# Will this change to a Trainium2 kernel pass its check?

The kernel runs 3 model parts in a row (t5enc, olmod, granited) on the 8 cores of one Trainium2 chip. It is written with Tile and Bass and kept as a source tree under src/, which a build step joins into one file. The check builds it, runs it in the instruction-level simulator with the race detector on, and compares the outputs with a reference. The source before the change passes.

## The change

~~~diff
--- a/src/granited/stages.py
+++ b/src/granited/stages.py
@@ -3,14 +3,12 @@
 from src.granited.attention import new_values, project, rotate, scores, softmax, transpose_weights, weighted_values
 from src.granited.config import BATCH, KCH, LAYERS
 from src.granited.consts import build_constants, build_patterns, build_rotations, gain_tile, transpose_gains, zero_backgrounds
-from src.granited.inputs import load_small
 from src.granited.keys import ALL_BLOCKS, join_kv, key_blocks
 from src.granited.mlp import down, gather_hidden, hidden
 from src.granited.norm import scaled_input
 from src.granited.oproj import gather_mix, project_out
 from src.granited.residual import add_and_gather, finish, own_slice, transpose_input, transpose_own
 def prepare(k):
-    load_small(k)
     build_constants(k)
     build_patterns(k)
     zero_backgrounds(k, ("rot_q0", [P]), ("rot_q1", [P]), ("rot_k", [P]))
--- a/src/olmod/consts.py
+++ b/src/olmod/consts.py
@@ -47,8 +47,9 @@
         out=b[:, 4], in_=b[:, 4], compare_op=ALU.is_ge, fill=1.0, base=SG * GP, pattern=[[0, GP], [-1, SG]], channel_multiplier=-SG
     )
     k.perm_f = k.sb("perm_f", [P, NR, NT, GP], F32)
-    k.perm = k.sb("perm", [P, NR, NT, GP], BF16)
     by_row = k.ident_f[:].rearrange("p (t s i) -> p s t i", t=NT, s=4)[:, :NR]
     nc.gpsimd.tensor_copy(k.perm_f[:], by_row)
-    nc.gpsimd.tensor_copy(k.perm[:], by_row)
+def build_late_constants(k):
+    k.perm = k.sb("perm", [P, NR, NT, GP], BF16)
+    k.nc.vector.tensor_copy(k.perm[:], k.perm_f[:])
 
--- a/src/olmod/plan.py
+++ b/src/olmod/plan.py
@@ -38,11 +38,12 @@
     [(J.at + PAGE, J.end), Q.whole, H.whole],
     {
         "zeros": 1024, "ident_f": 512, "ones_f": 512, "row_b": 1536, "row_g": 1024, "kt_new": 3072, "v_new": 3072,
-        "mask_b": 1280, "qm": 768, "rot": 512, "perm_f": 384, "perm": 192, "mask_a": 64, "eps": 32, "cols": 32,
+        "mask_b": 1280, "qm": 768, "rot": 512, "perm": 192, "cols": 32,
     },
 )
+PLACES |= pack([(E.at + 3072 + 544, E.end)], {"perm_f": 384, "mask_a": 64, "eps": 32})
 PLACES |= pack(
-    [(O.at, O.at + 3072), (S.at, S.end - 1024), (E.at + 3072 + 544, E.end)],
+    [(O.at, O.at + 3072), (S.at, S.end - 1024)],
     {
         "xt": 1536, "sq": 384, "ss_mine": 384, "qkg": 768, "vn": 512, "ss_row": 32, "ss_junk": 384, "scales": 32, "mx": 32, "m": 32,
         "nb": 32, "sums": 32, "den": 32, "diag_den": 384, "rden": 384, "mixt": 192, "ss_a": 32, "r_a": 32, "diag": 96,
--- a/src/schedule.py
+++ b/src/schedule.py
@@ -27,10 +27,10 @@
     t5enc.open_attention(enc)
     t5enc.attend(enc)
     part = encoder_parts(enc)
-    first_loads = lambda: olmo.loads.until("k", behind=enc.last_mm)
     olmod.alloc_x(olmo)
-    t5enc.feed_forward(enc, olmo.xn, first_loads, lambda: columns_to_rows(enc.exchange, olmo.xn, part()))
+    t5enc.feed_forward(enc, olmo.xn, lambda: olmo.loads.take(behind=enc.last_mm), lambda: first_rows(enc, olmo, part))
     encoder_to_olmo(enc, olmo, part)
+    granited_inputs.load_small(gran)
     olmod.project(olmo)
     olmod.attend(olmo, part)
     granited.prepare(gran)
@@ -50,16 +50,19 @@
             t5enc_output.send_output(enc, n)
         return enc.yown[n]
     return part
+def first_rows(enc, olmo, part):
+    columns_to_rows(enc.exchange, olmo.xn, part())
+    olmod_inputs.load_rows(olmo)
+    olmod_consts.build_constants(olmo)
+    olmod_consts.build_attention_constants(olmo)
 def encoder_to_olmo(enc, olmo, part):
     olmod.alloc_landing(olmo)
     t5enc_output.open_outputs(enc, olmo.landing)
     olmo.loads.until("out")
     t5enc_output.send_output(enc, 0)
     part()
-    olmod_inputs.load_rows(olmo)
-    olmod_consts.build_constants(olmo)
     part()
-    olmod_consts.build_attention_constants(olmo)
+    olmod_consts.build_late_constants(olmo)
     enc.nc.scalar.preload_act_table_set("natural_log_exp_and_others")
     olmod.alloc_sends(olmo)
 def olmo_to_granite(enc, olmo, gran):
--- a/src/t5enc/stages.py
+++ b/src/t5enc/stages.py
@@ -119,20 +119,21 @@
     gate_up(k, 0, 2, (1,), third)
     ffn_hidden(k, 0, 2, *third)
     gate_up_whole(k, 0, 3)
+    beside()
     gate_up_whole(k, 0, 4)
+    beside()
     k.exchange.close()
     k.exchange.open([*k.hidall[1], landing], sends=FT + 1, stream="hid")
     last = ffn_banks(k, 0)
     ffn_matmuls(k, 1, 0, "g", last[0])
     rstd_chain(k, 1)
     ffn_matmuls(k, 1, 0, "u", last[1])
+    beside()
     rstd_spread(k, 1)
     ffn_hidden(k, 1, 0, *last)
     for j in range(1, FT):
         gate_up_whole(k, 1, j)
-        if j == 1:
+        if j == 2:
             first_rows()
-        if j == FT - 2:
-            beside()
     k.exchange.close()
 
~~~

## Review

The diff moves olmod constants earlier, moves perm_f, mask_a and eps to the E region, and splits the first loads. The question now is where each olmod tile is placed.

~~~text
$ cat -n src/olmod/plan.py | sed -n '1,80p'
1	from src.common.arena import pack, place, places
2	from src.common.spans import A, B, C, D, E, F, H, I, J, K, L, M, N, O, Q, S
3	from src.olmod.config import NG
4	PAGE = 4096
5	def _pages(span):
6	    return [span.at + PAGE * g for g in range(span.size // PAGE)]
7	_KEYS = _pages(L) + _pages(K) + _pages(D)
8	assert len(_KEYS) == NG
9	PLACES = {
10	    "wqkv": places(8192, I.at, N.at, M.at),
11	    "k": places(PAGE, *_KEYS),
12	    "v": places(PAGE, *_KEYS),
13	    "kt": place(F.at, PAGE, 6),
14	    "wo": place(I.at, 8192),
15	    "z_mine": place(I.at + PAGE, PAGE),
16	    "gate": places(8192, F.at, F.at + 16384, L.at, K.at),
17	    "up": places(8192, F.at + 8192, M.at, L.at + 8192, K.at + 8192),
18	    "down": place(A.at, 8192, 3),
19	    "down_f": place(B.at, PAGE),
20	    "down_q": place(B.at + PAGE, 2048, 2),
21	    "x1n": place(B.at + 2 * PAGE, PAGE),
22	    "res": place(B.at + 3 * PAGE, 2048),
23	    "sg": place(B.at + 4 * PAGE, PAGE),
24	    "xn": place(J.at, PAGE),
25	    "gains": place(S.end - 1024, 1024),
26	    "d_mine": place(E.at + 3072, 544),
27	    "e": place(N.at, 4352),
28	    "et": place(N.at + 4352, 3264),
29	    "x1t": place(N.at, 1536),
30	    "mt_all": place(N.at + 1536, 1536),
31	    "junk": place(N.at + 3072, 256, 2),
32	    "hidt": place(N.at + 3584, 384, 2),
33	}
34	PLACES |= pack(
35	    [C.whole], {"ss_all": 384, "a_all": 4096, "b_all": 4160, "z_all": 4096, "d_all": 2080, "a_mine": 512, "b_mine": 544, "ss_m": 32}
36	)
37	PLACES |= pack(
38	    [(J.at + PAGE, J.end), Q.whole, H.whole],
39	    {
40	        "zeros": 1024, "ident_f": 512, "ones_f": 512, "row_b": 1536, "row_g": 1024, "kt_new": 3072, "v_new": 3072,
41	        "mask_b": 1280, "qm": 768, "rot": 512, "perm_f": 384, "perm": 192, "mask_a": 64, "eps": 32, "cols": 32,
42	    },
43	)
44	PLACES |= pack(
45	    [(O.at, O.at + 3072), (S.at, S.end - 1024), (E.at + 3072 + 544, E.end)],
46	    {
47	        "xt": 1536, "sq": 384, "ss_mine": 384, "qkg": 768, "vn": 512, "ss_row": 32, "ss_junk": 384, "scales": 32, "mx": 32, "m": 32,
48	        "nb": 32, "sums": 32, "den": 32, "diag_den": 384, "rden": 384, "mixt": 192, "ss_a": 32, "r_a": 32, "diag": 96,
49	        "ss_parts": 32, "hid": (1024, 2),
50	    },
51	)
52	BANKS = {
53	    "tp": (7, 5, 6),
54	    "b": (0, 1, 2, 3, 4),
55	}
~~~

The diff shows olmod's build_constants and build_attention_constants moved into the encoder's feed-forward. The question here is which instructions build these constants and which tiles they read and write.

~~~text
$ cat -n src/olmod/consts.py | sed -n '1,60p'
1	from src.common.consts import filled, rotation, rows_to_all, rows_to_columns
2	from src.common.types import ALU, BF16, F32, P
3	from src.olmod.config import B, EPS, GP, HD, NEG, NG, NL, NR, NT, SG
4	def build_constants(k):
5	    nc = k.nc
6	    k.ident_f = k.sb("ident_f", [P, P], F32)
7	    nc.vector.tensor_copy(k.ident_f[:], k.const["ident"][:])
8	    k.ones_f = filled(k, "ones_f", [P, P], F32, 1.0)
9	    k.zeros = filled(k, "zeros", [P, 512], BF16, 0.0)
10	    k.eps = filled(k, "eps", [P, 1], F32, EPS)
11	def build_gains(k):
12	    nc = k.nc
13	    ps = k.ps("b", [B, 2, NL], F32)
14	    flat = lambda t: t[:].rearrange("b k n -> b (k n)")
15	    rows_to_all(nc, flat(ps), flat(k.row_g), k.const["ones"])
16	    k.gains = k.sb("gains", [B, 2, NL], BF16)
17	    nc.vector.tensor_copy(k.gains[:], ps[:])
18	def build_rotation(k):
19	    nc = k.nc
20	    nc.vector.tensor_scalar(k.row_b[:, 1, 64:128], k.row_b[:, 1, 64:128], -1.0, None, ALU.mult)
21	    ps = k.ps("b", [P, 6], F32)
22	    rows_to_columns(nc, ps, [k.row_b[:, i, :] for i in range(6)], k.const["ones"][0:1, 0:1])
23	    cols = k.sb("cols", [P, 6], F32)
24	    nc.vector.tensor_copy(cols[:], ps[:])
25	    k.gqk = cols[:, 2:6]
26	    k.rot = k.sb("rot", [P, P], F32)
27	    swaps = [(slice(lo, lo + 64), k.ident_f[:, 64 - lo : 128 - lo]) for lo in (0, 64)]
28	    rotation(nc, k.rot[:], k.ident_f[:], swaps, cols[:, 0:1], cols[:, 1:2])
29	def build_attention_constants(k):
30	    nc = k.nc
31	    zeroed = lambda name, shape: filled(k, name, shape, BF16, 0.0, nc.gpsimd)
32	    k.kt_new = zeroed("kt_new", [P, NG, GP, SG])
33	    k.qm = zeroed("qm", [P, NR, NT, 32])
34	    k.v_new = zeroed("v_new", [P, NG, HD])
35	    a = k.mask_a = filled(k, "mask_a", [P, NT, GP], BF16, NEG, nc.gpsimd)
36	    nc.gpsimd.affine_select(
37	        out=a[:], in_=a[:], compare_op=ALU.not_equal, fill=0.0, base=0, pattern=[[0, NT], [-1, GP]], channel_multiplier=1
38	    )
39	    nc.gpsimd.affine_select(
40	        out=a[:], in_=a[:], compare_op=ALU.is_ge, fill=0.0, base=GP, pattern=[[0, NT], [0, GP]], channel_multiplier=-1
41	    )
42	    b = k.mask_b = filled(k, "mask_b", [P, 5, GP, SG], BF16, 1.0, nc.gpsimd)
43	    nc.gpsimd.affine_select(
44	        out=b[:], in_=b[:], compare_op=ALU.is_equal, fill=0.0, base=0, pattern=[[0, 5], [-1, GP], [0, SG]], channel_multiplier=1
45	    )
46	    nc.gpsimd.affine_select(
47	        out=b[:, 4], in_=b[:, 4], compare_op=ALU.is_ge, fill=1.0, base=SG * GP, pattern=[[0, GP], [-1, SG]], channel_multiplier=-SG
48	    )
49	    k.perm_f = k.sb("perm_f", [P, NR, NT, GP], F32)
50	    k.perm = k.sb("perm", [P, NR, NT, GP], BF16)
51	    by_row = k.ident_f[:].rearrange("p (t s i) -> p s t i", t=NT, s=4)[:, :NR]
52	    nc.gpsimd.tensor_copy(k.perm_f[:], by_row)
53	    nc.gpsimd.tensor_copy(k.perm[:], by_row)
~~~

The plan names spans by letter. The question here is at which offset each span lies and how large it is.

~~~text
$ cat -n src/common/spans.py | sed -n '1,50p'
1	from dataclasses import dataclass
2	@dataclass(frozen=True)
3	class Span:
4	    at: int
5	    size: int
6	    @property
7	    def end(self):
8	        return self.at + self.size
9	    @property
10	    def whole(self):
11	        return self.at, self.end
12	_NEXT = [0]
13	def _span(size):
14	    at = _NEXT[0]
15	    _NEXT[0] += size
16	    return Span(at, size)
17	A = _span(24576)
18	B = _span(20480)
19	C = _span(16384)
20	D = _span(8192)
21	E = _span(4096)
22	F = _span(24576)
23	G = _span(12288)
24	H = _span(3072)
25	I = _span(8192)
26	J = _span(6144)
27	K = _span(24576)
28	L = _span(16384)
29	M = _span(12288)
30	N = _span(8192)
31	O = _span(6144)
32	Q = _span(10752)
33	S = _span(5984)
34	SHARED = _span(512)
35	SBUF_BYTES = 212832
36	assert _NEXT[0] == SBUF_BYTES, _NEXT
~~~

Three tiles move by the pack function. The question here is how pack and the arena place tiles.

~~~text
$ cat -n src/common/arena.py | sed -n '1,80p'
1	import math
2	from dataclasses import dataclass
3	import concourse.bass as bass
4	from src.common.spans import SHARED
5	from src.common.types import P, size_of
6	BANK_BYTES = 2048
7	BANKS = 8
8	@dataclass(frozen=True)
9	class Place:
10	    slots: tuple
11	    size: int
12	def place(at, size, slots=1):
13	    return Place(tuple(at + i * size for i in range(slots)), size)
14	def places(size, *at):
15	    return Place(at, size)
16	def pack(spans, sizes):
17	    spans, out = [list(s) for s in spans], {}
18	    for name, size in sizes.items():
19	        size, slots = size if isinstance(size, tuple) else (size, 1)
20	        size = -(-size // 32) * 32
21	        span = next((s for s in spans if s[1] - s[0] >= size * slots), None)
22	        assert span, f"no room for {name} ({size} x {slots}): {spans}"
23	        out[name] = place(span[0], size, slots)
24	        span[0] += size * slots
25	    return out
26	class Arena:
27	    def __init__(self, tc, stack):
28	        self.sbuf = stack.enter_context(tc.tile_pool(name="arena", bufs=1))
29	        self.psum = stack.enter_context(tc.tile_pool(name="banks", bufs=1, space=bass.MemoryType.PSUM))
30	        self.made = 0
31	    def _label(self, name):
32	        self.made += 1
33	        return f"{name}_{self.made}"
34	    def sbuf_tile(self, name, shape, dtype, at):
35	        label = self._label(name)
36	        return self.sbuf.tile(shape, dtype, name=label, tag=label, offset=at)
37	    def psum_tile(self, name, shape, dtype, bank):
38	        label = self._label(name)
39	        return self.psum.tile(shape, dtype, name=label, tag=label, offset=bank * BANK_BYTES)
40	class Plan:
41	    def __init__(self, prefix, places, banks):
42	        self.prefix, self.places, self.banks, self.turn = prefix, places, banks, {}
43	        for name, p in places.items():
44	            assert all(at % 32 == 0 and 0 <= at and at + p.size <= SHARED.at for at in p.slots), (prefix, name, p)
45	    def take(self, kind, name, slot, n):
46	        if slot is None:
47	            slot = self.turn[kind, name] = (self.turn.get((kind, name), -1) + 1) % n
48	        return slot % n
49	    def sb(self, arena, name, shape, dtype, slot=None, skip=0):
50	        where = self.places[name]
51	        size = math.prod(shape[1:]) * size_of(dtype)
52	        assert shape[0] <= P and skip + size <= where.size, f"{self.prefix}.{name}: {skip} + {size} bytes in {where}"
53	        at = where.slots[self.take("sb", name, slot, len(where.slots))] + skip
54	        return arena.sbuf_tile(f"{self.prefix}_{name}", shape, dtype, at)
55	    def ps(self, arena, name, shape, dtype, slot=None):
56	        ring = self.banks[name]
57	        size = math.prod(shape[1:]) * size_of(dtype)
58	        bank = ring[self.take("ps", name, slot, len(ring))]
59	        assert bank * BANK_BYTES + size <= BANKS * BANK_BYTES, f"{self.prefix}.{name}: bank {bank} + {size} bytes"
60	        return arena.psum_tile(f"{self.prefix}_ps_{name}", shape, dtype, bank)
~~~

The diff moves load_small before olmod's projection. The question here is which tiles load_small writes and through which queue.

~~~text
$ cat -n src/granited/inputs.py | sed -n '1,60p'
1	from src.common.stream import Load, LoadList, by_chunk, by_partition
2	from src.common.types import BF16, OWN, P
3	from src.granited.config import BATCHES, E, HID, KCH, LAYERS
4	def load_list(k):
5	    k.w, units = {}, []
6	    for l in range(LAYERS):
7	        names = [(_wq, l), (_wkv, l)] if l else [(_kc, 0), (_wkv, 0), (_wq, 0)]
8	        names += [(_vc, l), (_wo, l), *((_wgu, l, half, which) for half in range(2) for which in range(2))]
9	        names += [(_kc, l + 1)] if l + 1 < LAYERS else []
10	        units += names + [(_wd, l, a) for a in range(2)]
11	    units = [(f"layer {args[0]}", lambda unit=unit, args=args: unit(k, *args)) for unit, *args in units]
12	    return LoadList(k.stream, k.name, units, batches=BATCHES)
13	def _tile(k, key, place, shape, slot=0):
14	    if key not in k.w:
15	        k.w[key] = k.sb(place, [P, *shape], BF16, slot=slot)
16	    return k.w[key]
17	def _rows(k, name, l):
18	    return by_partition(k.ins[name][l], KCH)
19	def _wq(k, l):
20	    return [Load(_tile(k, ("wq", l), "wq", [KCH, 256], l), _rows(k, "w_q", l))]
21	def _wkv(k, l):
22	    return [Load(_tile(k, (name, l), name, [KCH, E]), _rows(k, "w_" + name[1], l)) for name in ("wk", "wv")]
23	def _kc(k, l):
24	    return [Load(_tile(k, ("kc", l), "kc", [64 * E], l), k.ins["k_past"][l].rearrange("b o (q s) e -> (b o q) (s e)", q=4))]
25	def _vc(k, l):
26	    src = k.ins["v_past"][l].rearrange("(b1 b2) o (p c) e -> (b2 o p) b1 (c e)", b2=2, c=4)
27	    return [Load(_tile(k, ("vc", l), "vc", [16, 4 * E]), src)]
28	def _wo(k, l):
29	    return [Load(_tile(k, ("wo", l), "wo", [KCH, OWN], l), by_chunk(k.ins["w_o"][l]))]
30	def _wgu(k, l, half, which):
31	    t = _tile(k, ("wgu", l, half), "wgu", [2, KCH // 2, HID], 2 * (l % 2) + half)
32	    rows = slice(half * KCH // 2, (half + 1) * KCH // 2)
33	    return [Load(t, _rows(k, ("w_gate", "w_up")[which], l)[:, rows, :], part=t[:, which])]
34	def _wd(k, l, a):
35	    t = _tile(k, ("wd", l, a), "wd", [KCH, OWN], 2 * (l % 2) + a)
36	    return [Load(t, k.ins["w_down"][l].rearrange("(a p c) n -> a p c n", a=2, c=KCH)[a])]
37	def load_small(k):
38	    k.gain_rows = k.sb("gain_rows", [2 * LAYERS, KCH * P], BF16)
39	    k.angles = k.sb("angles", [1, 2, 32], BF16)
40	    loads = [Load(k.angles, k.ins[name][:, :], part=k.angles[:, i, :]) for i, name in enumerate(("cos", "sin"))]
41	    for i, name in enumerate(("g_a", "g_m")):
42	        loads.append(Load(k.gain_rows, k.ins[name][:, :], part=k.gain_rows[LAYERS * i : LAYERS * (i + 1), :]))
43	    k.stream.small("granited_rows", loads, k.nc.scalar)
~~~

The question here is where the granited tiles are placed.

~~~text
$ cat -n src/granited/plan.py | sed -n '1,80p'
1	from src.common.arena import pack, place, places
2	from src.common.spans import A, B, C, D, E, F, G, H, I, J, K, L, M, N, O, Q, S
3	from src.granited.config import BATCH, KT_PITCH
4	PLACES = {
5	    "kc": places(8192, D.at, I.at),
6	    "wq": places(8192, K.at + 16384, K.at),
7	    "wo": places(8192, K.at + 8192, B.at + 8192),
8	    "wk": place(G.at, 2048),
9	    "wv": place(G.at + 2048, 2048),
10	    "vc": place(G.at + 4096, 8192),
11	    "wkv": place(M.at + 8192, 4096),
12	    "gain_rows": place(M.at + 8192, 4096),
13	    "gains": place(H.end - 192, 192),
14	    "gain_g_a": place(H.end - 1216, 1024),
15	    "own_half": place(H.end - 1280, 64),
16	    "angles_wide": place(H.end - 1792, 512),
17	    "wgu": places(16384, L.at, F.at, A.at, A.at + 16384),
18	    "wd": places(8192, F.at + 16384, M.at, C.at, C.at + 8192),
19	}
20	assert A.end == B.at
21	PLACES |= pack([(N.at, O.end)], {"mg": (1024, 2), "xm": (1024, 2), "hg": (2048, 2), "xa": (1024, 2), "out": 4096})
22	PLACES |= pack(
23	    [Q.whole, (B.at + 16384, B.end)],
24	    {
25	        "kt": 2 * BATCH * KT_PITCH, "rot_q0": 256, "rot_q1": 256, "rot_k": 256, "mask": 64, "ones_d": 256, "eps": 32, "angles": 128,
26	        "keep": 256, "swap": 256, "cos_sin": 32, "rot_full": 256, "rep_m": 256, "xt_in": 1024, "x_own": 512,
27	    },
28	)
29	PLACES |= pack(
30	    [J.whole, S.whole, E.whole, (H.at, H.end - 1280)],
31	    {
32	        "ptx": 4352, "gain_g_m": 1024, "xr": (256, 2), "qx": 2112, "xg": 1024, "qkv": 192, "vrep": 256, "p": 512, "vxp": 256,
33	        "mixn": 128, "hz": 512, "th": 512, "zu": 512, "hid": 256, "last": 128, "mix_send": (256, 2), "x_send": (128, 2),
34	        "h_send": (256, 2), "fin": 512, "diag": (128, 2), "dsum": (32, 2), "hi": (64, 2), "lo": (64, 2), "root": (128, 2),
35	        "rstd": (128, 2), "bias": (32, 2), "sums": (32, 2), "pn": (32, 2), "tot": (32, 2), "rinv": (32, 2), "pr": (32, 2), "hr": (32, 2),
36	    },
37	)
38	BANKS = {
39	    "s": (0,),
40	    "kt": (2, 3),
41	    "first": (5, 6),
42	    "mm": (4, 5, 6),
43	    "small": (7,),
44	}
~~~

The olmod pack fits without E (O and S hold it), and granited's angles lies in Q or B. A hazard is angles against olmod's Q tiles. Which sizes does the config file give?

~~~text
$ grep -rnE = src/granited/config.py
2:LAYERS = 3
3:BATCH = 32
4:KCH = D // P
5:GRP = 4
6:E = 64
7:HID = 512
8:KT_PITCH = 130
9:EPS = 1e-5
10:START, FREE, GATHERED = 4, 3, 5
11:BATCHES = (2, 3, 3, 4, 1, 3, 2, 4, 1, 1, 0, 0)
13:    columns, cache = (None, None, EVERY), (None, None, EVERY, None, None)
14:    names = ("w_q", "w_k", "w_v", "w_o", "w_gate", "w_up", "w_down")
~~~

granited kt is 2*32*130 = 8320, so angles lies at Q+9440 to Q+9568, while olmod mask_b lies at Q+8704 to Q+9984. The early constants must serve olmod. The question here is in which stages olmod reads them.

~~~text
$ cat -n src/olmod/stages.py | sed -n '1,80p'
1	from src.common.exchange import halves
2	from src.common.matmul import warm_pe
3	from src.common.types import BF16, CORES, F32, P
4	from src.olmod.attention import (
5	    denominators, keys_transpose, mix_to_rows, open_scores, scores, softmax, transpose_weights, weighted_values,
6	)
7	from src.olmod.config import B, DC, FH, HC, NG, NL, NR, NT, WARM_A, WARM_B, WARM_X, WARM_Z
8	from src.olmod.consts import build_gains, build_rotation
9	from src.olmod.mlp import down, finish_down, gate_up, silu_product, sum_partials, transpose_hidden
10	from src.olmod.oproj import first_residual, first_residual_rows, output_projection, residual_on_pe
11	from src.olmod.output import second_residual
12	from src.olmod.qkv import project_qk, project_v, rotate_qk, row_scales, transpose_x
13	from src.olmod.rows import ROW, ROWS2
14	def alloc_x(k):
15	    k.xn = k.sb("xn", [B, CORES, NL], BF16)
16	    k.x = k.xn[:].rearrange("b r n -> b (r n)")
17	def alloc_landing(k):
18	    k.ss_all = k.sb("ss_all", [CORES, 2 * B], F32)
19	    k.a_all = k.sb("a_all", [B, CORES, NL], BF16)
20	    k.b_all = k.sb("b_all", [B, CORES, ROW], F32)
21	    k.z_all = k.sb("z_all", [B, CORES, NL], BF16)
22	    k.d_all = k.sb("d_all", [ROWS2, 4, ROW], F32)
23	    k.nc.gpsimd.memset(k.d_all[:], 0.0)
24	    k.ss_m = k.sb("ss_m", [ROWS2, 1], F32)
25	    k.nc.gpsimd.memset(k.ss_m[:], 1.0)
26	    k.landing = [k.ss_all, k.a_all, k.b_all, k.z_all, k.d_all]
27	    k.v_dram = k.nc.dram_tensor("v_new_rows", [B, NL], BF16)
28	def alloc_sends(k):
29	    k.a_mine, k.b_mine = k.sb("a_mine", [B, NL], BF16), k.sb("b_mine", [B, ROW], F32)
30	    k.hid = [k.sb("hid", [B, HC], BF16) for _ in range(2)]
31	    k.hidt = [k.sb("hidt", [P, FH, B], BF16) for _ in range(2)]
32	    k.junk = [k.sb("junk", [B, P], BF16) for _ in range(2)]
33	def project(k):
34	    transpose_x(k)
35	    project_qk(k)
36	    k.loads.take()
37	    k.exchange.stack_row(k.ss_all, k.ss_mine)
38	def attend(k, idle):
39	    build_rotation(k)
40	    rotate_qk(k)
41	    kt = {}
42	    for g in range(NG):
43	        kt[g] = keys_transpose(k, g)
44	        k.loads.take()
45	        if g == 2:
46	            open_scores(k)
47	        if g == NT - 1:
48	            project_v(k)
49	        if g % NT == 0 and g:
50	            scores(k, g // NT - 1, kt)
51	    row_scales(k)
52	    scores(k, NR - 1, kt)
53	    k.loads.take(2)
54	    softmax(k)
55	    idle()
56	    transpose_weights(k)
57	    for g in range(NG):
58	        weighted_values(k, g)
59	        if g == 3:
60	            denominators(k)
61	        if g in (NT - 1, 2 * NT - 1):
62	            k.loads.take()
63	    mix_to_rows(k)
64	    k.exchange.gather_rows(k.a_all, k.a_mine, B)
65	def feed_forward(k, idle, next_loads):
66	    ex = k.exchange
67	    build_gains(k)
68	    idle()
69	    warm_pe(k, WARM_A, k.zeros, ring="tp")
70	    output_projection(k)
71	    ex.gather_rows(k.b_all, k.b_mine, B)
72	    residual_on_pe(k)
73	    next_loads(False)
74	    idle()
75	    k.loads.take(2)
76	    next_loads(True)
77	    warm_pe(k, WARM_B, k.zeros, ring="tp")
78	    warm_pe(k, WARM_X, k.zeros, k.b_all[:].bitcast(BF16)[:, 0, :8], ring="tp")
79	    first_residual(k)
80	    k.nc.scalar.preload_act_table_set("silu_and_others")
~~~

The arena's SBUF tiles are placed by offset in one pool. The question here is what the docs say on overlapping tiles with a given offset and the manual schedule.

~~~text
$ grep -rnE 'offset=|manual_schedule|overlap' docs
(library or docs, not printed)
~~~

The grep in docs pointed to trainium-docs/programming-models/02-tile.md line 48 on tiles with offsets. The question here is what a tile's first write waits for when earlier tiles lie on its bytes.

~~~text
$ cat -n docs/trainium-docs/programming-models/02-tile.md | sed -n '44,70p'
(library or docs, not printed)
~~~

The diff of src/schedule.py shows olmod.attend after the new place of load_small. The question here is where the scores read mask_b.

~~~text
$ cat -n src/olmod/attention.py | sed -n '1,80p'
1	from src.common.activation import exp_rows, row_max, scale_rows
2	from src.common.matmul import accumulate, side_by_side
3	from src.common.norms import sum_partitions
4	from src.common.transpose import copier, transposes
5	from src.common.types import ALU, AX, BF16, F32, P
6	from src.olmod.config import B, GP, HD, HL, NG, NJ, NJ1, NR, NT, PAIRS
7	def keys_transpose(k, g):
8	    kt = k.sb("kt", [P, NJ, P], BF16)
9	    n = 4 if g == NG - 1 else 8
10	    for turn, j0 in enumerate(range(0, NJ, n)):
11	        ps = k.ps("tp", [P, n, P], BF16)
12	        transposes(k.nc, ps, [k.kc[g][:, (j0 + j) * HD : (j0 + j + 1) * HD] for j in range(n)], k.const["ident"])
13	        copier(k.nc, turn)[1](kt[:, j0 : j0 + n, :], ps[:])
14	    return kt
15	def _column_tiles(ps):
16	    return [ps[32 * t : 32 * t + 32, :] for t in range(NT)]
17	def open_scores(k):
18	    k.ps_s = [k.ps("b", [P, 512 if i < 4 else P], F32) for i in range(5)]
19	    a = k.mask_a[:].rearrange("p s i -> p (s i)")
20	    for i, ps in enumerate(k.ps_s):
21	        b = k.mask_b[:, :4] if i < 4 else k.mask_b[:, 4:]
22	        side_by_side(k.nc, _column_tiles(ps), [[(a, b)] * NT], stop=False)
23	def scores(k, rnd, kt):
24	    for i in (4, 0, 1, 2, 3):
25	        ps = k.ps_s[i]
26	        cols = lambda g: kt[g][:, 4 * i : 4 * i + 4, :] if i < 4 else k.kt_new[:, g]
27	        step = [(k.qm[:, rnd, t, :], cols(NT * rnd + t)) for t in range(NT)]
28	        side_by_side(k.nc, _column_tiles(ps), [step], start=False, stop=rnd == NR - 1)
29	def softmax(k):
30	    nc = k.nc
31	    mx, m, nb = k.sb("mx", [P, 5], F32), k.sb("m", [P, 1], F32), k.sb("nb", [P, 1], F32)
32	    order = (4, 0, 1, 2, 3)
33	    for i in order:
34	        row_max(nc, mx[:, i : i + 1], k.ps_s[i][:])
35	        if i == 4:
36	            scale_rows(nc, mx[:, 4:5], mx[:, 4:5], k.r_new)
37	    row_max(nc, m[:], mx[:])
38	    nc.vector.tensor_scalar(nb[:], m[:], k.scales[:, 0:1], -1.0, ALU.mult, ALU.mult)
39	    k.e = k.sb("e", [P, NJ1 * P], BF16)
40	    k.sums = k.sb("sums", [P, 5], F32)
41	    for i, ps in enumerate(k.ps_s):
42	        new = i == 4
43	        e = k.e[:, 512 * i : 512 * i + (P if new else 512)]
44	        exp_rows(nc, e, ps[:], nb[:], k.sums[:, i : i + 1], k.scales[:, new : new + 1])
45	def transpose_weights(k):
46	    k.et = k.sb("et", [P, NJ1, PAIRS], BF16)
47	    perm = k.perm[:].rearrange("p s t i -> p (s t i)")
48	    for j0, j1 in ((0, 8), (8, NJ1)):
49	        ps = k.ps("tp", [P, j1 - j0, PAIRS], BF16)
50	        transposes(k.nc, ps, [k.e[:, P * j : P * (j + 1)] for j in range(j0, j1)], perm)
51	        k.nc.vector.tensor_copy(k.et[:, j0:j1, :], ps[:])
52	def denominators(k):
53	    nc = k.nc
54	    den = k.sb("den", [P, 1], F32)
55	    nc.vector.tensor_reduce(den[:], k.sums[:], AX.X, ALU.add)
56	    nc.vector.reciprocal(den[:], den[:])
57	    diag = k.sb("diag_den", [P, PAIRS], F32)
58	    scale_rows(nc, diag[:], k.perm_f[:].rearrange("p s t i -> p (s t i)"), den[:])
59	    ps = k.ps("b", [P, PAIRS], F32)
60	    sum_partitions(nc, ps[:], [diag[:]], k.ones_f[:])
61	    k.rden = k.sb("rden", [P, PAIRS], F32)
62	    nc.vector.tensor_copy(k.rden[:], ps[:])
63	def weighted_values(k, g):
64	    if g == 0:
65	        k.ps_mix = k.ps("b", [P, PAIRS], F32)
66	    cols = slice(g * GP, (g + 1) * GP)
67	    value = lambda j: k.vc[g][:, j * HD : (j + 1) * HD] if j < NJ else k.v_new[:, g, :]
68	    accumulate(k.nc, k.ps_mix[:, cols], [(value(j), k.et[:, j, cols]) for j in range(NJ1)])
69	def mix_to_rows(k):
70	    nc = k.nc
71	    mt = k.sb("mixt", [P, HL, B], BF16)
72	    by_head = lambda t: t[:].rearrange("p (b h) -> p h b", h=HL)
73	    nc.vector.tensor_tensor(mt[:], by_head(k.ps_mix), by_head(k.rden), ALU.mult)
74	    ps = k.ps("tp", [B, HL, HD], BF16)
75	    transposes(nc, ps, [mt[:, h, :] for h in range(HL)], k.const["ident"])
76	    nc.vector.tensor_copy(k.a_mine[:], ps[:].rearrange("b h e -> b (h e)"))
~~~

open_scores (src/olmod/attention.py lines 20 to 22) reads mask_b after the new place of load_small; the Tile page, line 48, makes a tile's first write wait for the last use of tiles written earlier there. Which engine does the copy at turn 1 in keys_transpose use?

~~~text
$ grep -rnE 'def copier|nc\.scalar\.|nc\.vector\.tensor_copy|engines|turn' src/common/transpose.py
2:    return [rows[:, c::n] for c in (range(n) if which is None else which)]
7:    return last
14:def copier(nc, turn):
15:    return ((nc.vector, nc.vector.tensor_copy), (nc.scalar, nc.scalar.copy))[turn % 2]
~~~

copier takes nc.scalar.copy at odd turns (src/common/transpose.py line 15), and the manual schedule keeps each engine's written order. Does the build find the cycle through mask_b and angles?

## Verdict

1. The change moves olmod's build_constants and build_attention_constants into first_rows (perm is built later, in build_late_constants), three tiles into E, and load_small ahead of olmod.project.
2. The olmod rest fits O and S without the end of E. In E, d_mine ends at E+3616, where perm_f, mask_a and eps start; granited's pack likely ends below E+3616.
3. The weightiest risk: granited angles follows kt (2*32*130 = 8320), three rot tiles (768), mask (64), ones_d (256) and eps (32), so it lies at Q+9440 to Q+9568. olmod mask_b lies at Q+8704 to Q+9984.
4. Before, load_small ran in granited.prepare, after olmod.attend and the last read of mask_b in open_scores.
5. Now mask_b is written in first_rows, the angles load is issued on nc.scalar before olmod.project, and open_scores reads mask_b later.
6. Tile makes the first write of angles wait for the last use of mask_b, on PE.
7. PE reaches it behind keys_transpose, whose odd-turn copies use nc.scalar.copy, written behind the load in the manual order.
8. Scalar waits for PE and PE for Scalar: likely "Deadlock detected!" at build.

Forecast: deadlock.

## The check

~~~text
tile_stack_t5enc_olmod_granited.py: 49 modules, 2319 lines
E   concourse.bass_interp.DeadlockException: Deadlock detected!
E   Tile granited_angles_413_2754 (needed by I-8817, InstRemoteWaitInc from src/common/stream.py:53) is waiting for a slot of tag 'granited_angles_413' (without tag= or offset=, a tile's tag is its name) of pool 'arena' (bufs=1); live tiles on the bytes of that tag's free slots: olmod_mask_b_367_2152.
E   If tiles on the same bytes must be live at the same time, give one of them other bytes, for example with offset= or a larger ring window.
Core 0 deadlocked waiting for tile slot granited_angles_413_2754 (space=SB, bytes=16384, tag=Some("granited_angles_413_arena_95")) in I-8817
(cores stuck: [0]; every core's waits and its program are in check.log)
1 failed
~~~

## Finding the cause

The build found the cycle: angles waits for mask_b. A free home for angles is sought in H: olmod's rot, perm and cols take H to H+736, granited's fixed tiles start at H+1280. Which other lines of src/ place tiles in H?

~~~text
$ grep -rnE '\bH\.(at|end|whole)|_MIX \+|F\.at \+|"angles"|angles_wide|k\.angles' src
src/olmod/plan.py:16:    "gate": places(8192, F.at, F.at + 16384, L.at, K.at),
src/olmod/plan.py:17:    "up": places(8192, F.at + 8192, M.at, L.at + 8192, K.at + 8192),
src/olmod/plan.py:38:    [(J.at + PAGE, J.end), Q.whole, H.whole],
src/granited/inputs.py:39:    k.angles = k.sb("angles", [1, 2, 32], BF16)
src/granited/inputs.py:40:    loads = [Load(k.angles, k.ins[name][:, :], part=k.angles[:, i, :]) for i, name in enumerate(("cos", "sin"))]
src/granited/consts.py:33:    wide = k.sb("angles_wide", [1, 2, 4, 32], BF16)
src/granited/consts.py:34:    v.tensor_copy(wide[:], k.angles[:].unsqueeze(2).to_broadcast([1, 2, 4, 32]))
src/granited/plan.py:13:    "gains": place(H.end - 192, 192),
src/granited/plan.py:14:    "gain_g_a": place(H.end - 1216, 1024),
src/granited/plan.py:15:    "own_half": place(H.end - 1280, 64),
src/granited/plan.py:16:    "angles_wide": place(H.end - 1792, 512),
src/granited/plan.py:18:    "wd": places(8192, F.at + 16384, M.at, C.at, C.at + 8192),
src/granited/plan.py:25:        "kt": 2 * BATCH * KT_PITCH, "rot_q0": 256, "rot_q1": 256, "rot_k": 256, "mask": 64, "ones_d": 256, "eps": 32, "angles": 128,
src/granited/plan.py:30:    [J.whole, S.whole, E.whole, (H.at, H.end - 1280)],
src/t5enc/plan.py:6:assert J.end == K.at == _MIX + 54272
src/t5enc/plan.py:22:    "qT": place(_MIX + 3072, 3072),
src/t5enc/plan.py:23:    "v": place(_MIX + 6144, 3072),
src/t5enc/plan.py:24:    "Z": place(_MIX + 9216, 2 * ZW, 4),
src/t5enc/plan.py:25:    "SB": place(_MIX + 20480, 4 * T, 3),
src/t5enc/plan.py:26:    "P": place(_MIX + 29696, 2 * T, 4),
src/t5enc/plan.py:27:    "PT": place(_MIX + 35840, 4 * TT * HALF, 2),
src/t5enc/plan.py:28:    "warm": place(_MIX + 20480, 1024),
src/t5enc/plan.py:29:    "junk": place(_MIX + 23552, 1536),
src/t5enc/plan.py:30:    "junk2": place(_MIX + 35840, 1536),
src/t5enc/plan.py:31:    "hidall": places(6144, *(F.at + 6144 * j for j in range(FT)), *(A.at + 6144 * j for j in range(FT - 1)), F.at + 6144 * FT),
src/t5enc/plan.py:32:    "Rh": place(H.at, 3072),
src/t5enc/plan.py:46:assert PLACES["sq"].slots[-1] + 768 == Q.end and D.end == E.at and G.end == H.at
~~~

Among the lines the grep lists for H are Rh of the encoder (whole H), olmod's pack, and granited's fixed tiles from H.end-1792 upward. H+736 to H+1280 holds no tile of olmod and no fixed tile of granited, but the encoder's Rh covers it. Does the kernel pass with angles at H.end-1920?

The message names the angles tile of granited, needed by an InstRemoteWaitInc from src/common/stream.py line 53 and waiting for bytes on which olmod's mask_b is live. In src/granited/plan.py the pack of Q puts angles at Q+9440 (8320 + 768 + 64 + 256 + 32), 128 bytes long; in src/olmod/plan.py mask_b lies at Q+8704 to Q+9984. The schedule line of the change that calls load_small before olmod.project set it off: mask_b is written in first_rows and read in open_scores (src/olmod/attention.py lines 20 to 22), which PE reaches behind copies on nc.scalar (src/common/transpose.py line 15). The angles load stands ahead of those copies on nc.scalar, so it waits for a reader that waits for it. Before, load_small ran after olmod.attend.

~~~diff
--- a/src/granited/plan.py
+++ b/src/granited/plan.py
@@ -14,6 +14,7 @@
     "gain_g_a": place(H.end - 1216, 1024),
     "own_half": place(H.end - 1280, 64),
     "angles_wide": place(H.end - 1792, 512),
+    "angles": place(H.end - 1920, 128),
     "wgu": places(16384, L.at, F.at, A.at, A.at + 16384),
     "wd": places(8192, F.at + 16384, M.at, C.at, C.at + 8192),
 }
@@ -22,7 +23,7 @@
 PLACES |= pack(
     [Q.whole, (B.at + 16384, B.end)],
     {
-        "kt": 2 * BATCH * KT_PITCH, "rot_q0": 256, "rot_q1": 256, "rot_k": 256, "mask": 64, "ones_d": 256, "eps": 32, "angles": 128,
+        "kt": 2 * BATCH * KT_PITCH, "rot_q0": 256, "rot_q1": 256, "rot_k": 256, "mask": 64, "ones_d": 256, "eps": 32,
         "keep": 256, "swap": 256, "cos_sin": 32, "rot_full": 256, "rep_m": 256, "xt_in": 1024, "x_own": 512,
     },
 )
~~~

The kernel likely builds and passes: angles now lies at H+1152 to H+1280, above olmod's rot, perm and cols (H to H+736) and below angles_wide at H+1280, and the encoder's Rh there has likely had its last use before load_small.

~~~text
tile_stack_t5enc_olmod_granited.py: 49 modules, 2320 lines
Relative error of output 0 in the simulator: 3.908e-03
Relative error of output 1 in the simulator: 6.238e-03
Relative error of output 2 in the simulator: 7.130e-03
1 passed
~~~

The fix was run again with one part left out at a time (lines of the changed kernel):
- src/granited/plan.py:17: needed; without it: E   KeyError: 'angles'
- src/granited/plan.py:25: needed; without it: E   concourse.bass_interp.DeadlockException: Deadlock detected!

## Why

In src/granited/plan.py the pack put angles at Q+9440 to Q+9568, inside olmod's mask_b (Q+8704 to Q+9984). The change wrote the angles load on nc.scalar after mask_b's fill and before open_scores, where PE reads it. The load waited for that read; PE had keys_transpose ahead of it, whose odd-turn copies stand on nc.scalar behind the load. The build named angles as waiting and mask_b as live. With angles at H.end-1920 and load_small still early, the check passed; with the pack line left as it was, a deadlock returned. The runs do not isolate which nc.scalar instruction closes the circle.

In these runs, angles on bytes of mask_b held with its load written after mask_b's last read, failed with it written between fill and read, and held there on bytes apart from mask_b.

Read before the verdict: src/olmod/plan.py:1-80, src/olmod/consts.py:1-60, src/common/spans.py:1-50, src/common/arena.py:1-80, src/granited/inputs.py:1-60, src/granited/plan.py:1-80, src/olmod/stages.py:1-80, docs/trainium-docs/programming-models/02-tile.md:44-70, src/olmod/attention.py:1-80.
